# Will this change to a Trainium2 kernel pass its check?

The kernel runs 3 model parts in a row (pe, gru, lumina) on the 8 cores of one Trainium2 chip. It is written with Tile and Bass and kept as a source tree under src/, which a build step joins into one file. The check builds it, runs it in the instruction-level simulator with the race detector on, and compares the outputs with a reference. The source before the change passes.

## The change

~~~diff
--- a/src/common/banks.py
+++ b/src/common/banks.py
@@ -22,7 +22,8 @@
     ("gate_h", (4,), "gru", "gru", ()),
     ("state", (5, 6), "down", "gru", ()),
     ("warm_gru", (7,), "gru", "gru", ()),
-    ("late", (1, 3), "gru", "gru_out", ("gate_rx", "gate_z")),
+    ("shift", (7, 3), "gru", "gru", ("gate_z", "warm_gru")),
+    ("late", (1, 3), "gru", "gru_out", ("gate_rx", "gate_z", "shift")),
     ("norm_x", (0, 2), "gru_out", "l_in", ()),
     ("rows1_late", (5,), "gru_out", "l_in", ()),
     ("angles", (7,), "l_in", "l_in", ()),
--- a/src/common/consts.py
+++ b/src/common/consts.py
@@ -6,6 +6,7 @@
     ("k_minus", 1024, (P, P), BF, "start", "end"),
     ("k_neghalf", 3200, (P, 1), F32, "start", "end"),
     ("k_eps", 3232, (P, 2), F32, "start", "end"),
+    ("k_32th", 3968, (P, 1), BF, "start", "end"),
 )
 EPS_COLS = (1e-5, 1e-6)
 def tables():
@@ -23,6 +24,7 @@
     batch.load(nc.scalar, sb.k_mats[:, :, :].rearrange("p a b -> p (a b)"), packed[:, :])
     batch.load(nc.scalar, sb.k_minus[:, :], minus[:, :])
     nc.gpsimd.memset(sb.k_neghalf[:, :], -0.5)
+    nc.gpsimd.memset(sb.k_32th[:, :], 1 / 32)
     for i, eps in enumerate(EPS_COLS):
         inst = nc.gpsimd.memset(sb.k_eps[:, i : i + 1], eps)
     k.pool.chain(inst)
--- a/src/gru/layer.py
+++ b/src/gru/layer.py
@@ -1,5 +1,6 @@
 from src.common import banks, tables
 from src.common.lines import Batch
+from src.common.warm import warm
 from src.gru import load, output, state, steps
 def prefetch(k):
     up = k.up_done
@@ -19,9 +20,14 @@
         if c == 0:
             state.first(self.k, self.g, self.small, self.blank)
         self.last = mark
-def run(k, entry, start):
+def run(k, entry, start, fold):
     g, late = entry.g, output.Output(k, 2, 1, banks.of("late"))
-    steps.run(k, g, entry.last, {0: start, steps.STEPS - 1: late.seed})
+    def seed():
+        k.pe.after(k.act, fold.rows)
+        warm(k, banks.of("warm_gru"), 2)
+        late.seed()
+    fills = {s: fold.scale for s in range(1, 5)} | {5: fold.keep_shift}
+    steps.run(k, g, entry.last, {0: start, 4: fold.shift, 5: seed}, fills)
     tables.use(k, tables.ATTENTION)
     return g, late
 def early_rows(k, g):
--- a/src/gru/plan.py
+++ b/src/gru/plan.py
@@ -21,6 +21,6 @@
     ("g_n", A0 + 27392, (P, 192), F32, "gru", "gru"),
     ("g_t", A0 + 28160, (P, 192), F32, "gru", "gru"),
     ("g_y1", W_DN + 16384, (P, 2, 768), BF, "gru", "l_wo"),
-    ("g_yT", W_DN + 19456, (P, 6, 64), BF, "gru", "l_wo"),
+    ("g_yT", A0 + 17664, (P, 6, 64), BF, "gru", "l_wo"),
 )
 
--- a/src/gru/steps.py
+++ b/src/gru/steps.py
@@ -1,9 +1,8 @@
 from src.common import banks
 from src.common.names import ACT
-from src.common.warm import warm
 from src.gru import state
 from src.gru.config import EACH, FIRST_BLOCK, GROUPS, KC, SEQ, STEPS
-BANKS_RX, BANKS_Z, BANK_H, BANK_SPARE = banks.of("gate_rx"), banks.of("gate_z"), banks.of("gate_h"), banks.of("warm_gru")
+BANKS_RX, BANKS_Z, BANK_H = banks.of("gate_rx"), banks.of("gate_z"), banks.of("gate_h")
 GATES = {"r": slice(0, 1), "z": slice(1, 2), "n": slice(2, 3), "r n": slice(0, 3, 2)}
 FILL = ((5, 1), (7, 1))
 class Steps:
@@ -41,7 +40,7 @@
     for call in pieces[KC + 1 :]:
         call()
     return [*marks, of_state(k, g, s, "z", z, False)]
-def gates(k, g, s, marks):
+def gates(k, g, s, marks, fill):
     nc, sb = k.nc, k.sb
     rx, z, h = sb.bank(BANKS_RX[s // 2 % 2]), sb.bank(BANKS_Z[s // 2 % 2]), sb.bank(BANK_H)
     k.act.after(k.pe, marks[0])
@@ -50,6 +49,7 @@
     k.dve.after(k.pe, marks[1])
     k.dve.chain(nc.vector.tensor_mul(sb.g_t[:, :], sb.g_r[:, :], h[:, 0:EACH]))
     g.added[s] = k.dve.mark(nc.vector.tensor_add(sb.g_t[:, :], sb.g_t[:, :], rx[:, EACH : 2 * EACH]))
+    fill()
     k.act.after(k.pe, marks[2])
     k.act.after(k.dve, g.read.get(s - 1))
     sig_z = k.act.mark(nc.scalar.activation(out=sb.g_z[:, :], in_=z[:, 0:EACH], func=ACT.Sigmoid))
@@ -60,21 +60,19 @@
     zh = k.dve.mark(state.old(k, sb.g_zhb[:, :]))
     k.dve.after(k.act, tanh)
     return zh, k.dve.mark(state.minus_new(k, sb.g_nub[:, :]))
-def run(k, g, y_last, calls):
+def run(k, g, y_last, calls, fills):
     sb = k.sb
     for i in range(2):
         k.stream.wait(k.pe, f"g_w_in{i}")
     k.pe.after(k.dve, y_last)
     pieces = []
     for s in range(STEPS):
-        zh, new = gates(k, g, s, products(k, g, s))
+        zh, new = gates(k, g, s, products(k, g, s), fills.get(s, lambda: None))
         if s % 2 == 0 and s + 2 < STEPS:
             pieces = pair_pieces(k, s // 2 + 1)
         ahead, behind = FILL[s % 2]
         for call in pieces[:ahead]:
             call()
-        if not pieces:
-            warm(k, BANK_SPARE, 3 if s + 1 < STEPS else 2)
         if s in calls:
             calls[s]()
         state.turn(k, g, s + 1, zh, new, lambda: state.old(k, sb.g_zh[:, :]))
--- a/src/lumina/config.py
+++ b/src/lumina/config.py
@@ -8,6 +8,5 @@
 EPS = 1e-6
 SCALE = 0.125
 GRU_WIDTH = 768
-ORDER = tuple(range(12))
 SHIFT_A, GAIN_A, GATE_A, SHIFT_M, GAIN_M, GATE_M = range(6)
 
--- a/src/lumina/enter.py
+++ b/src/lumina/enter.py
@@ -1,8 +1,8 @@
 from src.common import banks, consts, norm, rope
 from src.common.lines import Batch
 from src.common.names import ACT, ALU, P
-from src.lumina import load, mod
-from src.lumina.config import EPS, GRU_WIDTH, ORDER, OWN, SHIFT_A, XC
+from src.lumina import load
+from src.lumina.config import EPS, GRU_WIDTH, OWN, XC
 BANK_ANGLES, BANKS_NORM = banks.of("angles"), banks.of("norm_x")
 def norm_and_send(k, g, late):
     nc, sb = k.nc, k.sb
@@ -39,17 +39,8 @@
     return angles.copied
 def blank(k):
     nc, sb = k.nc, k.sb
-    nc.vector.memset(sb.l_qa[64:128, :, :], 0.0)
-    nc.vector.memset(sb.l_ka[64:128, :, :], 1.0)
-    return k.dve.mark(nc.vector.memset(sb.l_va[:, :, :, :], 1.0))
-def spread(k, gains):
-    sb, marks = k.sb, []
-    k.act.after(k.dve, gains)
-    k.dve.after(k.dve, gains)
-    for i, c in enumerate(ORDER):
-        dst = sb.l_hT[:, c].rearrange("p (r t) -> p r t", t=32)
-        line = (k.dve, k.act, k.dve)[i % 3]
-        k.x.arrived(line, "nall")
-        marks.append((line, norm.affine(k, line, dst, sb.l_nall[:, :, c % XC], sb.l_g1[:, c : c + 1], mod.vector(k, SHIFT_A, c))))
-    return marks
+    k.pool.after(k.pe, k.down_done)
+    nc.gpsimd.memset(sb.l_qa[64:128, :, :], 0.0)
+    k.pool.chain(nc.gpsimd.memset(sb.l_ka[64:128, :, :], 1.0))
+    return k.pool.mark(nc.gpsimd.memset(sb.l_va[:, :, :, :], 1.0))
 
--- /dev/null
+++ b/src/lumina/fold.py
@@ -0,0 +1,51 @@
+from src.common import banks
+from src.common.names import ACT, ALU, P
+from src.lumina.config import KC, SHIFT_A, XC
+BANKS_SHIFT = banks.of("shift")
+PARTS = ((0, 384), (384, 192))
+class Fold:
+    def __init__(self, k):
+        self.k, self.scaled, self.folded, self.rows = k, [], [], 0
+        sb = k.sb
+        self.first = (sb.l_f0, sb.l_f1, sb.l_f2, sb.l_f3, sb.l_f4, sb.l_f5)
+    def ready(self, line):
+        for i in range(5):
+            self.k.stream.wait(line, f"l_qkv{i}")
+        line.after(self.k.dve, self.k.gains)
+    def scale(self):
+        k, c = self.k, len(self.scaled)
+        self.ready(k.act)
+        inst = k.nc.scalar.activation(out=self.first[c][:, :], in_=k.sb.l_w_qkv[:, c], func=ACT.Copy, scale=k.sb.l_g1[:, c : c + 1])
+        self.scaled.append(k.act.mark(inst))
+    def shift(self):
+        k, sb = self.k, self.k.sb
+        self.ready(k.pe)
+        for c in range(KC):
+            j = c % 4
+            lhs = sb.l_sh[:, c : c + 1].broadcast_to([P, 32])
+            for bank, (at, n) in zip(BANKS_SHIFT, PARTS):
+                out = sb.bank(bank)[32 * j : 32 * j + 32, 0:n]
+                inst = k.nc.tensor.matmul(out, lhsT=lhs, rhs=sb.l_w_qkv[:, c, at : at + n], start=c < 4, stop=c >= KC - 4, skip_group_check=True)
+        self.shifted = k.pe.mark(inst)
+    def keep_shift(self):
+        k = self.k
+        k.act.after(k.pe, self.shifted)
+        for bank, (at, n) in zip(BANKS_SHIFT, PARTS):
+            self.rows = k.act.mark(k.nc.scalar.copy(k.sb.l_brow[:, at : at + n], k.sb.bank(bank)[:, 0:n]))
+    def weights(self):
+        k, sb = self.k, self.k.sb
+        k.dve.after(k.pe, self.shifted)
+        for c in range(XC):
+            k.dve.after(k.act, self.scaled[c])
+            w = sb.l_w_qkv
+            inst = k.nc.vector.scalar_tensor_tensor(
+                out=w[:, c], in0=w[:, c + XC], scalar=sb.l_g1[:, c + XC : c + XC + 1], in1=self.first[c][:, :], op0=ALU.mult, op1=ALU.add
+            )
+            self.folded.append(k.dve.mark(inst))
+    def seed(self, out, at, n, turned):
+        k, sb = self.k, self.k.sb
+        k.pe.after(k.act, self.rows)
+        rows, by = sb.l_brow[:, at : at + n], sb.k_32th[:, :].broadcast_to([P, out.shape[1] if turned else P])
+        lhs, rhs = (rows, by) if turned else (by, rows)
+        k.nc.tensor.matmul(out, lhsT=lhs, rhs=rhs, start=True, stop=False, skip_group_check=True)
+
--- a/src/lumina/layer.py
+++ b/src/lumina/layer.py
@@ -1,4 +1,4 @@
-from src.lumina import attention, enter, load, mod, output, project
+from src.lumina import attention, enter, load, output, project
 def prefetch_early(k):
     for key, out, in_ in load.projection_weights(k):
         k.stream.push(key, out, in_, [(k.pe, k.up_done[7])])
@@ -10,8 +10,8 @@
         self.batch, self.mark = enter.load_angles(k), None
     def make(self, k):
         self.mark = enter.tables(k, self.batch)
-def project_heads(k, angles, ones):
-    return project.run(k, enter.spread(k, mod.gains(k)), angles, ones)
+def project_heads(k, fold, angles, ones):
+    return project.run(k, fold, angles, ones)
 def weigh_heads(k, turns, v):
     output.partials(k, attention.run(k, turns, v))
 def middle(k, x):
--- a/src/lumina/mod.py
+++ b/src/lumina/mod.py
@@ -1,6 +1,6 @@
 from src.common import banks, vectors
 from src.common.names import ACT, P
-from src.lumina.config import GAIN_A, GAIN_M, KC
+from src.lumina.config import GAIN_A, GAIN_M, KC, SHIFT_A
 BANK = banks.of("mod")
 def vector(k, which, c=0, count=1):
     at = KC * which + c
@@ -39,6 +39,7 @@
 def gains(k):
     nc, sb = k.nc, k.sb
     k.x.arrived(k.dve, "mod")
+    nc.vector.tensor_copy(sb.l_sh[:, :], vector(k, SHIFT_A, 0, KC))
     nc.vector.tensor_scalar_add(sb.l_g1[:, :], vector(k, GAIN_A, 0, KC), 1.0)
     return k.dve.mark(nc.vector.tensor_scalar_add(sb.l_g2[:, :], vector(k, GAIN_M, 0, KC), 1.0))
 
--- a/src/lumina/plan.py
+++ b/src/lumina/plan.py
@@ -1,5 +1,5 @@
 from src.common.names import BF, F32, P
-from src.pe.plan import A0
+from src.pe.plan import A0, W_DN
 W0 = 68608
 V0 = 4096
 L0, L1 = A0, A0 + 29184 + 18048
@@ -24,7 +24,15 @@
     ("l_cx", L0 + 1920, (P, 6, 32), F32, "l_in", "l_in"),
     ("l_sqx", L0 + 2688, (P, 6, 32), BF, "l_in", "l_in"),
     ("l_rx", L0 + 3072, (P, 2, 32), F32, "l_in", "l_in"),
-    ("l_nall", L0 + 7680, (P, 8, 6, 32), BF, "up", "l_in"),
+    ("l_nall", L0 + 7680, (P, 8, 6, 32), BF, "up", "l_qkv"),
+    ("l_sh", 3936, (P, 12), BF, "start", "end"),
+    ("l_brow", W0 + 22272, (P, 576), BF, "gru", "l_qkv"),
+    ("l_f0", L0 + 5120, (P, 576), F32, "gru", "l_in"),
+    ("l_f1", L0 + 10752, (P, 576), F32, "gru", "l_in"),
+    ("l_f2", L0 + 13056, (P, 576), F32, "gru", "l_in"),
+    ("l_f3", L0 + 15360, (P, 576), F32, "gru", "l_in"),
+    ("l_f4", L0 + 52480, (P, 576), F32, "gru", "l_in"),
+    ("l_f5", W0 + 19968, (P, 576), F32, "gru", "l_in"),
     ("l_xT", L1, (P, 6, 32), BF, "l_in", "l_wo"),
     ("l_angx", W0 + 84480, (P, 8, 2, 32, 2), BF, "gru", "l_in"),
     ("l_angn", W0 + 86528, (P, 2, 2, 32), BF, "gru", "l_in"),
@@ -32,16 +40,15 @@
     ("l_sinT", W0 + 87296, (P, 256), BF, "gru", "l_qkv"),
     ("l_recv", V0, (P, 8, 384), BF, "l_in", "l_down"),
     ("l_h2all", V0 + 6144, (P, 8, 12, 32), BF, "l_in", "l_ff"),
-    ("l_hT", V0 + 12288, (P, 12, 256), BF, "l_in", "l_qkv"),
     ("l_sq", V0 + 18432, (P, 3, 256), BF, "l_qkv", "l_qkv"),
     ("l_rs", V0 + 19968, (P, 3, 256), F32, "l_qkv", "l_qkv"),
     ("l_ln", V0 + 23040, (P, 3, 256), F32, "l_qkv", "l_qkv"),
     ("l_qg", V0 + 26112, (P, 3, 256), BF, "l_qkv", "l_qkv"),
     ("l_t1", V0 + 27648, (P, 3, 256), BF, "l_qkv", "l_qkv"),
     ("l_t2", V0 + 29184, (P, 3, 256), BF, "l_qkv", "l_qkv"),
-    ("l_qa", V0 + 30720, (P, 3, 256), BF, "l_in", "l_att"),
-    ("l_ka", V0 + 32256, (P, 3, 256), BF, "l_in", "l_att"),
-    ("l_va", V0 + 33792, (P, 2, 3, 128), BF, "l_in", "l_att"),
+    ("l_qa", W_DN + 19456, (P, 3, 256), BF, "gru", "l_att"),
+    ("l_ka", W_DN + 20992, (P, 3, 256), BF, "gru", "l_att"),
+    ("l_va", W_DN + 22528, (P, 2, 3, 128), BF, "gru", "l_att"),
     ("l_PT", V0 + 35328, (P, 3, 2, 256), BF, "l_att", "l_att"),
     ("l_lnr", V0 + 38400, (P, 2, 256), F32, "l_att", "l_att"),
     ("l_rl", V0 + 40448, (P, 2, 256), F32, "l_att", "l_att"),
--- a/src/lumina/project.py
+++ b/src/lumina/project.py
@@ -1,8 +1,7 @@
 from src.common import banks, consts, norm, rope, vectors
 from src.common.names import ACT, ALU, P
-from src.lumina.config import EPS, KC, ORDER, TOKENS
+from src.lumina.config import EPS, TOKENS, XC
 BANKS, BANKS_MEAN, BANKS_V = banks.of("pack"), banks.of("mean"), banks.of("l_v")
-LOADS = (("l_qkv0",), ("l_qkv1",), ("l_qkv2", "l_qkv3"))
 def packs(sb):
     low, high = slice(0, 64), slice(64, 128)
     return (
@@ -10,14 +9,17 @@
         ("lumina_gk", [(low, sb.l_ka[0:64, 0]), (high, sb.l_ka[0:64, 1])]),
         ("lumina_gqk", [(low, sb.l_qa[0:64, 2]), (high, sb.l_ka[0:64, 2])]),
     )
-def product(k, i, h):
+def seed(k, fold):
+    for i in range(3):
+        fold.seed(k.sb.bank(BANKS[i])[:, 0:TOKENS], i * P, P, True)
+    for t in range(2):
+        fold.seed(k.sb.bank(BANKS_V[t])[:, 0:192], 384, 192, False)
+def product(k, i, fold):
     nc, sb = k.nc, k.sb
     ps = sb.bank(BANKS[i])[:, 0:TOKENS]
-    for key in LOADS[i]:
-        k.stream.wait(k.pe, key)
-    for j, c in enumerate(ORDER):
-        k.pe.after(*h[j])
-        inst = nc.tensor.matmul(ps, lhsT=sb.l_w_qkv[:, c, i * P : (i + 1) * P], rhs=sb.l_hT[:, c], start=(j == 0), stop=(j == KC - 1))
+    for c in range(XC):
+        k.pe.after(k.dve, fold.folded[c])
+        inst = nc.tensor.matmul(ps, lhsT=sb.l_w_qkv[:, c, i * P : (i + 1) * P], rhs=sb.l_nall[:, :, c], start=False, stop=(c == XC - 1), skip_group_check=True)
     raw = k.pe.mark(inst)
     k.act.after(k.pe, raw)
     return raw, k.act.mark(nc.scalar.activation(out=sb.l_sq[:, i], in_=ps, func=ACT.Square))
@@ -30,33 +32,36 @@
     k.dve.after(k.pe, raw)
     k.dve.after(k.act, m)
     return k.dve.mark(nc.vector.scalar_tensor_tensor(out=sb.l_qg[:, i], in0=sb.bank(BANKS[i])[:, 0:TOKENS], scalar=vectors.col(k, gain), in1=sb.l_rs[:, i], op0=ALU.mult, op1=ALU.mult))
-def values(k, t, h):
+def values(k, t):
     nc, sb = k.nc, k.sb
     ps = sb.bank(BANKS_V[t])[:, 0:192]
-    k.stream.wait(k.pe, "l_qkv4")
-    for c in range(KC):
-        inst = nc.tensor.matmul(ps, lhsT=sb.l_hT[:, c, t * P : (t + 1) * P], rhs=sb.l_w_qkv[:, c, 384:576], start=(c == 0), stop=(c == KC - 1))
+    for c in range(XC):
+        for i in range(4):
+            rows = ps[32 * i : 32 * i + 32]
+            inst = nc.tensor.matmul(rows, lhsT=sb.l_nall[:, 4 * t + i, c], rhs=sb.l_w_qkv[:, c, 384:576], start=False, stop=(c == XC - 1), skip_group_check=True)
     k.act.after(k.pe, k.pe.mark(inst))
     for head in range(3):
         at = 64 * (head % 2)
         inst = nc.scalar.copy(sb.l_va[:, t, head, at : at + 64], ps[:, 64 * head : 64 * head + 64])
     return k.act.mark(inst)
-def run(k, h, tables, ones):
+def run(k, fold, tables, ones):
     sb = k.sb
     raws, squares, turns = {}, {}, {}
     plan = packs(sb)
     k.pe.after(k.act, tables)
-    raws[0], squares[0] = product(k, 0, h)
-    raws[1], squares[1] = product(k, 1, h)
+    seed(k, fold)
+    k.x.arrived(k.pe, "nall")
+    raws[0], squares[0] = product(k, 0, fold)
+    raws[1], squares[1] = product(k, 1, fold)
     normed = {0: head_norm(k, 0, raws[0], squares[0], plan[0][0])}
-    raws[2], squares[2] = product(k, 2, h)
+    raws[2], squares[2] = product(k, 2, fold)
     normed[1] = head_norm(k, 1, raws[1], squares[1], plan[1][0])
-    k.act.after(k.dve, ones)
-    values(k, 0, h)
+    k.act.after(k.pool, ones)
+    values(k, 0)
     normed[2] = head_norm(k, 2, raws[2], squares[2], plan[2][0])
     for i in range(3):
         if i == 1:
-            v = values(k, 1, h)
+            v = values(k, 1)
         k.dve.after(k.act, tables)
         turns[i] = rope.rotate(k, sb.l_qg[:, i], (k.dve, normed[i]), TOKENS, sb.l_cosT[:, :], sb.l_sinT[:, :], BANKS[i], (k.dve, normed[i]), sb.l_t1[:, i], sb.l_t2[:, i], plan[i][1])
     return turns, v
--- a/src/main.py
+++ b/src/main.py
@@ -17,6 +17,7 @@
         self.pool, self.sp = Line(tc, nc.gpsimd, "pool"), Line(tc, nc.sync, "sp")
         self.stream, self.x = Stream(tc, self.sp), Exchange(tc, nc)
         self.up_done, self.wo_done, self.down_done, self.cols, self.mod, self.norms, self.send_free = {}, 0, 0, 0, 0, None, 0
+        self.gains = 0
         self.sb = Arena(tc.nc, [*consts.ROWS, *vectors.ROWS, *pe_plan.ROWS, *gru_plan.ROWS, *lumina_plan.ROWS])
         consts.name_matrices(self.sb)
 def input_shard_spec():
--- a/src/pe/layer.py
+++ b/src/pe/layer.py
@@ -60,6 +60,7 @@
         k.x.departed(line, k.x.sent)
     gru_layer.prefetch(k)
     lumina_layer.prefetch_early(k)
+    k.gains = mod.gains(k)
     entry = gru_layer.Entry(k, gru_layer.small_loads(k, [(k.pe, k.wo_done)]))
     return mlp.down(k, act, x2_mark, entry.chunk), entry
 
--- a/src/schedule.py
+++ b/src/schedule.py
@@ -5,7 +5,7 @@
 from src.common.warm import warm
 from src.gru import layer as gru
 from src.gru.output import rows as rows_of
-from src.lumina import enter, plan
+from src.lumina import enter, fold, plan
 from src.lumina import layer as lumina
 from src.lumina import mlp as mlp_of_lumina
 from src.pe import layer as pe
@@ -18,10 +18,12 @@
     y0, y1, y2 = Rows(k, "y0", 160, 1024), Rows(k, "y1", 96, 768), Rows(k, "y2", 32, 1536)
     with passage(k, "trunk", plan.trunk_use(sb.rows), (), (y0, y1)):
         y, entry = pe.run(k)
-        angles = lumina.Angles(k)
-        g, late = gru.run(k, entry, lambda: lumina.prefetch_late(k))
+        angles, ones, folded = lumina.Angles(k), enter.blank(k), fold.Fold(k)
+        g, late = gru.run(k, entry, lambda: lumina.prefetch_late(k), folded)
         x = enter.norm_and_send(k, g, late)
-        ones = enter.blank(k)
+        folded.scale()
+        folded.scale()
+        folded.weights()
         last = rows_of(k, sb.l_xT[:, :, :], (k.dve, x), banks.of("rows1_late"), sb.g_y1[:, 1], k.act)
         wide, narrow = mlp.rows(k, y)
         k.pe.after(k.dve, narrow)
@@ -29,7 +31,7 @@
         k.x.arrived(k.pool, "nall")
         y0.send(k, 0, 128, sb.pe_y0n[:, 0], (k.act, wide))
         y0.send(k, 128, 32, sb.pe_y0n[0:32, 1], (k.dve, narrow))
-        turns, v = lumina.project_heads(k, angles.mark, ones)
+        turns, v = lumina.project_heads(k, folded, angles.mark, ones)
         y1.send(k, 64, 32, sb.g_y1[0:32, 1], (k.act, last))
         y1.send(k, 0, 64, sb.g_y1[0:64, 0], gru.early_rows(k, g))
     with passage(k, "heads", plan.HEADS_USE):
~~~

## Review

The diff moves l_qa, l_ka, l_va, g_yT and adds l_sh, l_brow, l_f0 to l_f5 in the plan files, and k_32th in src/common/consts.py. The first question is how src/lumina/plan.py places its rows, with which phases and which offsets, and which neighbours lie beside the new tiles.

~~~text
$ cat -n src/lumina/plan.py | sed -n '1,80p'
1	from src.common.names import BF, F32, P
2	from src.pe.plan import A0
3	W0 = 68608
4	V0 = 4096
5	L0, L1 = A0, A0 + 29184 + 18048
6	ROWS = (
7	    ("l_w_qkv", W0, (P, 12, 576), BF, "down", "l_qkv"),
8	    ("l_w_o", W0 + 13824, (P, 2, 1536), BF, "down", "l_wo"),
9	    ("l_w_mod0", A0 + 29184, (P, 12, 640), BF, "wo", "wo"),
10	    ("l_w_mod3", A0 + 44544, (P, 12, 128), BF, "wo", "wo"),
11	    ("l_w_mod1", 4096, (P, 12, 256), BF, "att", "wo"),
12	    ("l_w_mod2", A0 + 20736, (P, 12, 128), BF, "wo", "wo"),
13	    ("l_w_gate", W0 + 47616, (P, 12, 512), BF, "gru", "l_ff"),
14	    ("l_w_up", W0 + 59904, (P, 12, 512), BF, "gru", "l_ff"),
15	    ("l_w_down", W0 + 72192, (P, 4, 1536), BF, "gru", "l_down"),
16	    ("l_silu", 3264, (P, 12), BF, "start", "wo"),
17	    ("l_modown", 3296, (P, 9), F32, "start", "gru"),
18	    ("l_mod", 3360, (P, 8, 9), F32, "start", "end"),
19	    ("l_g1", 3648, (P, 12), F32, "start", "end"),
20	    ("l_g2", 3712, (P, 12), F32, "start", "end"),
21	    ("l_th", 3776, (P, 12), F32, "start", "gru"),
22	    ("l_c0", 3872, (P, 12), F32, "start", "gru"),
23	    ("l_nT", L0 + 1536, (P, 6, 32), BF, "l_in", "l_in"),
24	    ("l_cx", L0 + 1920, (P, 6, 32), F32, "l_in", "l_in"),
25	    ("l_sqx", L0 + 2688, (P, 6, 32), BF, "l_in", "l_in"),
26	    ("l_rx", L0 + 3072, (P, 2, 32), F32, "l_in", "l_in"),
27	    ("l_nall", L0 + 7680, (P, 8, 6, 32), BF, "up", "l_in"),
28	    ("l_xT", L1, (P, 6, 32), BF, "l_in", "l_wo"),
29	    ("l_angx", W0 + 84480, (P, 8, 2, 32, 2), BF, "gru", "l_in"),
30	    ("l_angn", W0 + 86528, (P, 2, 2, 32), BF, "gru", "l_in"),
31	    ("l_cosT", W0 + 86784, (P, 256), BF, "gru", "l_qkv"),
32	    ("l_sinT", W0 + 87296, (P, 256), BF, "gru", "l_qkv"),
33	    ("l_recv", V0, (P, 8, 384), BF, "l_in", "l_down"),
34	    ("l_h2all", V0 + 6144, (P, 8, 12, 32), BF, "l_in", "l_ff"),
35	    ("l_hT", V0 + 12288, (P, 12, 256), BF, "l_in", "l_qkv"),
36	    ("l_sq", V0 + 18432, (P, 3, 256), BF, "l_qkv", "l_qkv"),
37	    ("l_rs", V0 + 19968, (P, 3, 256), F32, "l_qkv", "l_qkv"),
38	    ("l_ln", V0 + 23040, (P, 3, 256), F32, "l_qkv", "l_qkv"),
39	    ("l_qg", V0 + 26112, (P, 3, 256), BF, "l_qkv", "l_qkv"),
40	    ("l_t1", V0 + 27648, (P, 3, 256), BF, "l_qkv", "l_qkv"),
41	    ("l_t2", V0 + 29184, (P, 3, 256), BF, "l_qkv", "l_qkv"),
42	    ("l_qa", V0 + 30720, (P, 3, 256), BF, "l_in", "l_att"),
43	    ("l_ka", V0 + 32256, (P, 3, 256), BF, "l_in", "l_att"),
44	    ("l_va", V0 + 33792, (P, 2, 3, 128), BF, "l_in", "l_att"),
45	    ("l_PT", V0 + 35328, (P, 3, 2, 256), BF, "l_att", "l_att"),
46	    ("l_lnr", V0 + 38400, (P, 2, 256), F32, "l_att", "l_att"),
47	    ("l_rl", V0 + 40448, (P, 2, 256), F32, "l_att", "l_att"),
48	    ("l_m2", V0 + 42496, (P, 6), BF, "l_att", "l_att"),
49	    ("l_mix", V0 + 42528, (P, 2, 256), BF, "l_att", "l_wo"),
50	    ("l_send", V0 + 43552, (P, 8, 12, 32), BF, "l_wo", "l_down"),
51	    ("l_x2", V0 + 18432, (P, 12, 32), F32, "l_wo", "l_down"),
52	    ("l_x2b", V0 + 19968, (P, 12, 32), BF, "l_wo", "l_wo"),
53	    ("l_c", V0 + 20736, (P, 12, 32), F32, "l_wo", "l_wo"),
54	    ("l_sq2", V0 + 22272, (P, 12, 32), BF, "l_wo", "l_wo"),
55	    ("l_rstd", V0 + 23040, (P, 2, 32), F32, "l_wo", "l_wo"),
56	    ("l_h2", V0 + 23296, (P, 12, 32), BF, "l_wo", "l_wo"),
57	    ("l_hid", V0 + 24064, (P, 4, 256), BF, "l_ff", "l_down"),
58	    ("l_sg", V0 + 26112, (P, 2, 256), F32, "l_ff", "l_ff"),
59	    ("l_c2", V0 + 28160, (P, 12, 32), F32, "l_down", "l_down"),
60	    ("l_y", V0 + 29696, (P, 12, 32), BF, "l_down", "end"),
61	    ("l_yn", V0 + 30464, (32, 1536), BF, "l_down", "end"),
62	)
63	AFTER_TRUNK = ("l_recv", "l_h2all", "l_PT", "l_lnr", "l_rl", "l_m2", "l_mix", "l_send", "l_x2", "l_x2b", "l_c", "l_sq2", "l_rstd", "l_h2", "l_hid", "l_sg", "l_c2", "l_y", "l_yn")
64	def trunk_use(rows):
65	    return [row[0] for row in rows if row[0] not in AFTER_TRUNK]
66	HEADS_USE = ("k_mats", "k_minus", "l_qa", "l_ka", "l_va", "l_m2", "l_PT", "l_lnr", "l_rl", "l_mix", "l_w_o", "l_send", "l_recv")
67	MIDDLE_USE = ("k_mats", "k_eps", "l_mod", "l_g2", "l_recv", "l_x2", "l_xT", "l_x2b", "l_c", "l_sq2", "l_rstd", "l_h2", "l_h2all")
68	TAIL_USE = (
69	    "k_mats", "l_mod", "l_recv", "l_x2", "l_h2all", "l_w_gate", "l_w_up", "l_w_down", "l_sg", "l_hid", "l_send", "l_c2", "l_y", "l_yn",
70	)
~~~

Rows of src/lumina/plan.py such as l_w_qkv, l_nall and l_recv give offsets relative to W0, A0 and V0; the values of A0 and W_DN were not shown. The diff imports both from src/pe/plan.py. Where does each lie in absolute bytes, and which trunk tiles overlap the new homes of l_qa, l_ka, l_va and l_f0 to l_f5?

~~~text
$ cat -n src/pe/plan.py | sed -n '1,80p'
1	from src.common.names import BF, F32, P
2	W_QKV, W_O, W_UP, W_DN, A0 = 4096, 10240, 26624, 92160, 157696
3	X_TILES = W_DN + 45056
4	DN_HEAD = 16
5	ROWS = (
6	    ("w_qkv", W_QKV, (P, 3, 8, P), BF, "start", "qkv"),
7	    ("w_o", W_O, (P, 8, 1024), BF, "start", "wo"),
8	    ("w_up", W_UP, (P, 8, 8, 512), BF, "start", "up"),
9	    ("w_dn", W_DN, (P, DN_HEAD, 1024), BF, "start", "down"),
10	    ("w_dn_tail", W_DN + DN_HEAD * 2048, (P, 32 - DN_HEAD, 1024), BF, "att", "down"),
11	    ("pe_x", X_TILES, (P, 10, 1024), BF, "start", "qkv"),
12	    ("pe_hT", A0, (P, 8, 1280), BF, "start", "qkv"),
13	    ("pe_hn", W_DN + 32768, (P, 4, 1024), BF, "start", "qkv"),
14	    ("pe_qb", A0 + 24576, (P, 2, 512), BF, "start", "qkv"),
15	    ("pe_t1", A0 + 26624, (P, 2, 512), BF, "start", "qkv"),
16	    ("pe_t2", W_DN + 40960, (P, 2, 512), BF, "start", "qkv"),
17	    ("pe_cvb", A0 + 28672, (P, P), F32, "start", "qkv"),
18	    ("pe_qa", A0 + 29184, (P, 2, 1280), BF, "start", "att"),
19	    ("pe_ka", A0 + 34304, (P, 2, 1280), BF, "start", "att"),
20	    ("pe_va", A0 + 39424, (P, 10, 256), BF, "start", "att"),
21	    ("pe_cosT", A0 + 44544, (P, 1280), BF, "start", "qkv"),
22	    ("pe_sinT", A0 + 47104, (P, 1280), BF, "start", "qkv"),
23	    ("pe_mixall", A0 + 49664, (P, 8, 160), BF, "start", "wo"),
24	    ("v_bqkv", A0 + 53504, (1, 3, P), BF, "start", "qkv"),
25	    ("pe_angn", A0 + 52224, (P, 2, 10, 32), BF, "start", "qkv"),
26	    ("pe_angx", W_DN + 43008, (P, 8, 2, 32, 2), BF, "start", "qkv"),
27	    ("pe_PT0", A0, (P, 10, 512), BF, "att", "att"),
28	    ("pe_PT1", A0 + 10240, (P, 10, 512), BF, "att", "att"),
29	    ("pe_m2", A0 + 20480, (P, 2, 4, 2), F32, "att", "att"),
30	    ("pe_m1", A0 + 20608, (P, 2, 4), BF, "att", "att"),
31	    ("pe_ln", A0 + 20672, (P, 512), F32, "att", "att"),
32	    ("pe_rl", A0 + 22720, (P, 512), F32, "att", "att"),
33	    ("pe_mix", A0 + 24768, (P, 8, 160), BF, "att", "wo"),
34	    ("pe_xo", A0 + 44544, (P, 2, 1024), BF, "att", "att"),
35	    ("pe_xT", A0 + 52224, (P, 8, 160), BF, "att", "wo"),
36	    ("pe_x2", A0, (P, 8, 160), F32, "wo", "down"),
37	    ("pe_x2b", A0 + 5120, (P, 8, 160), BF, "wo", "wo"),
38	    ("pe_c", A0 + 7680, (P, 8, 160), F32, "wo", "wo"),
39	    ("pe_sq", A0 + 12800, (P, 8, 160), BF, "wo", "wo"),
40	    ("pe_h2", A0 + 15360, (P, 8, 160), BF, "wo", "up"),
41	    ("pe_rstd", A0 + 17920, (P, 2, 160), F32, "wo", "wo"),
42	    ("pe_hid", A0 + 29184, (P, 32, 160), BF, "up", "down"),
43	    ("pe_y0", A0 + 19200, (P, 8, 160), BF, "down", "l_in"),
44	    ("pe_y0n", A0 + 21760, (P, 2, 1024), BF, "down", "l_qkv"),
45	)
~~~

The same question for the GRU rows, which the diff edits by moving g_yT: which offsets do the g_ tiles hold while the phase gru runs, and do any of them overlap l_f0 to l_f5, l_qa, l_ka, l_va or the new g_yT?

~~~text
$ cat -n src/gru/plan.py | sed -n '1,40p'
1	from src.common.names import BF, F32, P
2	from src.pe.plan import A0, W_DN
3	W0 = 4096
4	G0 = A0 + 29184 + 10240
5	ROWS = (
6	    ("g_w_in", W0, (P, 6, 2304), BF, "down", "gru"),
7	    ("g_w_back", W0 + 27648, (P, 6, 2304), BF, "down", "gru"),
8	    ("g_w_o", W0 + 55296, (P, 6, 768), BF, "down", "l_wo"),
9	    ("g_h", G0, (P, 192), F32, "down", "gru"),
10	    ("g_hs", G0 + 768, (P, 192), F32, "gru", "gru"),
11	    ("g_hb", G0 + 1536, (P, 192), BF, "down", "gru"),
12	    ("g_hT", G0 + 1920, (P, 6, 7, 32), BF, "down", "l_wo"),
13	    ("g_zh", G0 + 4608, (P, 192), F32, "gru", "gru"),
14	    ("g_nu", G0 + 5376, (P, 192), F32, "gru", "gru"),
15	    ("g_zhb", G0 + 6144, (P, 192), BF, "gru", "gru"),
16	    ("g_nub", G0 + 6528, (P, 192), BF, "gru", "gru"),
17	    ("g_b_in", G0 + 6912, (1, 2304), BF, "down", "gru"),
18	    ("g_b_o", G0 + 11520, (1, 768), BF, "down", "l_wo"),
19	    ("g_r", A0 + 25856, (P, 192), F32, "gru", "gru"),
20	    ("g_z", A0 + 26624, (P, 192), F32, "gru", "gru"),
21	    ("g_n", A0 + 27392, (P, 192), F32, "gru", "gru"),
22	    ("g_t", A0 + 28160, (P, 192), F32, "gru", "gru"),
23	    ("g_y1", W_DN + 16384, (P, 2, 768), BF, "gru", "l_wo"),
24	    ("g_yT", W_DN + 19456, (P, 6, 64), BF, "gru", "l_wo"),
25	)
~~~

Absolute bytes: l_f5 is 88576 to 90880, l_brow ends at 92032 before W_DN 92160; l_va ends at 116224, where l_w_gate begins; g_yT follows l_f3 at A0+17664. No live overlap shows there. Open hazards: the l_v and pack banks seeded early, banks 7 and 3 of shift, pool ordering of l_qa, l_ka and l_va, the stream wait on ACT, gains moved early, bytes 3936 and 3968. Which banks do pack, mean, l_v and the late ones share?

~~~text
$ cat -n src/common/banks.py | sed -n '1,75p'
1	from src.common.stages import STAGES
2	ROWS = (
3	    ("tile", (0, 1), "start", "qkv", ()),
4	    ("q", (2,), "start", "qkv", ()),
5	    ("k", (3,), "start", "qkv", ()),
6	    ("pair", (4, 5), "start", "qkv", ()),
7	    ("v", (6,), "start", "qkv", ()),
8	    ("spare", (7,), "start", "qkv", ()),
9	    ("max", (0, 1, 2, 3), "qkv", "att", ("tile", "q", "k")),
10	    ("score", (4, 5), "att", "att", ()),
11	    ("out", (6, 7), "att", "att", ()),
12	    ("own", (2, 3), "wo", "wo", ()),
13	    ("wo", (0, 1, 2, 3), "wo", "wo", ("own",)),
14	    ("norm", (4, 5), "wo", "wo", ()),
15	    ("mod", (7,), "wo", "up", ()),
16	    ("warm_wo", (6,), "wo", "wo", ()),
17	    ("up", (0, 1, 2, 3, 6, 7, 4, 5), "up", "up", ("mod",)),
18	    ("down", (0, 1, 2, 3), "down", "down", ()),
19	    ("rows0", (4, 7), "gru_out", "gru_out", ()),
20	    ("gate_rx", (0, 1), "gru", "gru", ()),
21	    ("gate_z", (2, 3), "gru", "gru", ()),
22	    ("gate_h", (4,), "gru", "gru", ()),
23	    ("state", (5, 6), "down", "gru", ()),
24	    ("warm_gru", (7,), "gru", "gru", ()),
25	    ("late", (1, 3), "gru", "gru_out", ("gate_rx", "gate_z")),
26	    ("norm_x", (0, 2), "gru_out", "l_in", ()),
27	    ("rows1_late", (5,), "gru_out", "l_in", ()),
28	    ("angles", (7,), "l_in", "l_in", ()),
29	    ("pack", (0, 1, 2), "l_qkv", "l_qkv", ()),
30	    ("mean", (3, 4, 5), "l_qkv", "l_qkv", ()),
31	    ("rows1_early", (3, 4), "l_qkv", "l_qkv", ("mean",)),
32	    ("l_v", (6, 7), "l_qkv", "l_qkv", ()),
33	    ("l_score", (0, 1, 2), "l_att", "l_att", ()),
34	    ("l_max", (3, 4, 5), "l_att", "l_att", ()),
35	    ("l_out", (3, 4, 5), "l_att", "l_att", ("l_max",)),
36	    ("l_row", (6, 7), "l_att", "l_att", ()),
37	    ("warm_att", (7,), "l_att", "l_att", ("l_row",)),
38	    ("part", (0, 1, 2, 6), "l_wo", "l_wo", ()),
39	    ("sum", (7, 0), "l_wo", "l_wo", ("part",)),
40	    ("l_norm", (3, 4), "l_wo", "l_wo", ()),
41	    ("warm_wo2", (5,), "l_wo", "l_wo", ()),
42	    ("gate", (0, 2), "l_ff", "l_ff", ()),
43	    ("gated", (1, 6), "l_ff", "l_ff", ()),
44	    ("part2", (3, 4, 5, 7), "l_down", "l_down", ()),
45	    ("sum2", (0, 6), "l_down", "l_down", ()),
46	    ("rows2", (1, 2), "l_down", "l_down", ()),
47	)
48	def checked(rows):
49	    stage, table = STAGES.index, {}
50	    for i, (name, banks, first, last, _) in enumerate(rows):
51	        for other, others, a, b, _ in rows[:i]:
52	            meet = stage(first) <= stage(b) and stage(a) <= stage(last) and set(banks) & set(others)
53	            assert not meet or other in rows[i][4], (other, name)
54	        table[name] = banks
55	    return table
56	TABLE = checked(ROWS)
57	def of(name):
58	    banks = TABLE[name]
59	    return banks[0] if len(banks) == 1 else banks
~~~

Bytes 3936 (l_sh) and 3968 (k_32th) remain open. The same look follows names of the diff: who defines or calls down_done, gains, stream push and wait, after, warm and STEPS in src?

~~~text
$ grep -rnE 'def (after|wait|push|mark|chain|arrived|warm|gains)|down_done|mod\.gains|^STEPS|"v_|k\.x\.(arrived|sent|departed)|pool\.after|pe_y0b|norms|"mod"|F32, "start", "end"|W_VEC|, 3[0-9]{3},|collect|self\.(seen|known|done)' src
src/main.py:19:        self.up_done, self.wo_done, self.down_done, self.cols, self.mod, self.norms, self.send_free = {}, 0, 0, 0, 0, None, 0
src/pe/first.py:49:    k.norms, p.last, p.angles = n, marks[2][2], angles.copied
src/pe/norm.py:19:    k.pool.after(k.dve, s.stats[t])
src/pe/output.py:27:        k.x.arrived(k.pe, f"mix{j}")
src/pe/layer.py:42:    k.x.arrived(k.sp, "mix2")
src/pe/layer.py:60:        k.x.departed(line, k.x.sent)
src/pe/mlp.py:47:    k.down_done = k.pe.n
src/pe/plan.py:24:    ("v_bqkv", A0 + 53504, (1, 3, P), BF, "start", "qkv"),
src/pe/attention.py:64:        k.pool.after(k.dve, s.divided[job])
src/gru/config.py:1:STEPS, SEQ, UNITS = 6, 16, 768
src/gru/layer.py:12:        k.pool.after(line, mark)
src/schedule.py:29:        k.x.arrived(k.pool, "nall")
src/schedule.py:41:        k.x.arrived(k.sp, "h2b")
src/schedule.py:48:        k.x.departed(k.pool, k.x.sent)
src/common/warm.py:1:def warm(k, bank, count):
src/common/banks.py:15:    ("mod", (7,), "wo", "up", ()),
src/common/banks.py:17:    ("up", (0, 1, 2, 3, 6, 7, 4, 5), "up", "up", ("mod",)),
src/common/lines.py:6:        self.seen = {}
src/common/lines.py:7:    def mark(self, inst):
src/common/lines.py:11:    def chain(self, inst):
src/common/lines.py:15:    def after(self, line, value):
src/common/lines.py:16:        if value and self.seen.get(line.name, 0) < value:
src/common/lines.py:18:            self.seen[line.name] = value
src/common/stream.py:8:    def push(self, key, out, in_, free=(), most=LANES):
src/common/stream.py:21:    def wait(self, line, key):
src/common/stream.py:25:    def arrived(self, line, i):
src/common/results.py:10:            k.pool.after(line, mark)
src/common/results.py:13:    def arrived(self, k, line):
src/common/results.py:15:            k.x.arrived(line, key)
src/common/consts.py:7:    ("k_neghalf", 3200, (P, 1), F32, "start", "end"),
src/common/consts.py:8:    ("k_eps", 3232, (P, 2), F32, "start", "end"),
src/common/rope.py:7:        k.pool.after(k.pe, self.turned)
src/common/vectors.py:16:    ("v_rows", 1792, (P, P), BF, "start", "att"),
src/common/vectors.py:17:    ("v_cols", 2048, (P, P), F32, "start", "end"),
src/common/vectors.py:18:    ("v_bols", 2560, (P, 8), F32, "start", "end"),
src/common/vectors.py:19:    ("v_bdls", 2592, (P, 8), F32, "start", "end"),
src/common/vectors.py:20:    ("v_ba", 2624, (P, 8), BF, "start", "end"),
src/common/vectors.py:21:    ("v_ga", 1536, (P, 8), BF, "start", "end"),
src/common/vectors.py:22:    ("v_gaf", 1568, (P, 8), F32, "start", "end"),
src/common/vectors.py:23:    ("v_cqk", 2656, (P, 2), F32, "start", "end"),
(72 lines in all)
~~~

The bank table shows l_v on 6 and 7, mean on 3 to 5 and pack on 0 to 2, so no bank of the early seeds meets mean; earlier readers of 0, 1, 2 and 7 stay open. STEPS is 6, so step 4 and 5 use gate_z bank 2 and shift may take bank 3. What do mark, chain and after in src/common/lines.py guarantee?

~~~text
$ cat -n src/common/lines.py | sed -n '1,60p'
1	class Line:
2	    def __init__(self, tc, engine, name):
3	        self.e, self.name = engine, name
4	        self.sem = tc.alloc_semaphore(f"line_{name}")
5	        self.n = 0
6	        self.seen = {}
7	    def mark(self, inst):
8	        inst.then_inc(self.sem, 1)
9	        self.n += 1
10	        return self.n
11	    def chain(self, inst):
12	        value = self.mark(inst)
13	        self.after(self, value)
14	        return value
15	    def after(self, line, value):
16	        if value and self.seen.get(line.name, 0) < value:
17	            self.e.wait_ge(line.sem, value)
18	            self.seen[line.name] = value
19	class Batch:
20	    def __init__(self, tc, name):
21	        self.name, self.sem, self.n = name, tc.alloc_semaphore(f"batch_{name}"), 0
22	    def load(self, engine, out, in_):
23	        engine.dma_start(out=out, in_=in_).then_inc(self.sem, 16)
24	        self.n += 16
25	        return self
26	    def done(self, line):
27	        if line.seen.get(self.name, 0) < self.n:
28	            line.e.wait_ge(self.sem, self.n)
29	            line.seen[self.name] = self.n
~~~

Lines 7-18: mark counts one per marked instruction, after waits for the count on the line semaphore, chain adds a wait of the engine on itself. That leaves open whether PE has any wait that covers the Pool memset of k_32th from src/common/consts.py. Where are the constants made and who waits on k.pool or its counts?

~~~text
$ grep -rnE 'consts\.|\(k\.pool,|k\.pool\.(mark|chain|n\b)|k_minus|k_neghalf|k_eps|k\.norms|mod\.|down_done|g_yT|pe_y0\b' src
src/main.py:19:        self.up_done, self.wo_done, self.down_done, self.cols, self.mod, self.norms, self.send_free = {}, 0, 0, 0, 0, None, 0
src/main.py:20:        self.sb = Arena(tc.nc, [*consts.ROWS, *vectors.ROWS, *pe_plan.ROWS, *gru_plan.ROWS, *lumina_plan.ROWS])
src/main.py:21:        consts.name_matrices(self.sb)
src/pe/first.py:10:    k.pool.chain(nc.gpsimd.memset(sb.pe_va[:, :, 64:192], 1.0))
src/pe/first.py:11:    k.pool.chain(nc.gpsimd.memset(sb.pe_qa[64:128, :, :], 0.0))
src/pe/first.py:12:    return k.pool.chain(nc.gpsimd.memset(sb.pe_ka[64:128, :, :], 1.0))
src/pe/first.py:18:    loads.consts.done(k.pe)
src/pe/first.py:49:    k.norms, p.last, p.angles = n, marks[2][2], angles.copied
src/pe/norm.py:20:    k.pool.chain(nc.gpsimd.tensor_scalar_add(rs, sb.v_mv[:, slot, 1:2], EPS))
src/pe/norm.py:21:    s.roots[t] = k.pool.mark(consts.inverse_root(k, rs, 1))
src/pe/norm.py:24:    k.dve.after(k.pool, s.roots[t])
src/pe/output.py:22:    k.dve.after(k.pool, k.cols)
src/pe/output.py:47:        consts.eps(k, EPS), BANKS_NORM, sb.pe_h2[:, :, :], lambda i: vectors.col(k, "pe_g_m", i), lambda i: vectors.col(k, "pe_b_m", i), idle,
src/pe/layer.py:19:    consts.load(k, loads.consts)
src/pe/layer.py:34:    silu = mod.condition(k, (k.pool, k.cols))
src/pe/layer.py:50:            mod.columns(k, silu, (6, 7))
src/pe/layer.py:53:            k.mod = mod.columns(k, silu, (0, 1, 2, 3, 4, 5, 8))
src/pe/layer.py:57:    act, x2_mark = mlp.up(k, h2, (mod.BANK, mod.send(k, k.mod, h2)))
src/pe/mlp.py:44:            nc.vector.scalar_tensor_tensor(out=sb.pe_y0[:, m], in0=ps, scalar=vectors.col(k, "pe_ls_m", m), in1=sb.pe_x2[:, m], op0=ALU.mult, op1=ALU.add)
src/pe/mlp.py:47:    k.down_done = k.pe.n
src/pe/mlp.py:54:        nc.tensor.transpose(a[:, m * P : (m + 1) * P], sb.pe_y0[:, m, 0:P], sb.k_ident[:, :])
src/pe/mlp.py:55:        inst = nc.tensor.transpose(b[:, m * P : (m + 1) * P], sb.pe_y0[:, m, P:OWN], sb.k_ident[:, :])
src/pe/plan.py:43:    ("pe_y0", A0 + 19200, (P, 8, 160), BF, "down", "l_in"),
src/pe/attention.py:70:    k.pe.after(k.pool, p.blank)
src/gru/output.py:12:            rhs = sb.pe_y0[:, m, x0 : x0 + self.n]
src/gru/layer.py:32:    mark = k.act.mark(k.nc.scalar.copy(sb.g_yT[:, :, :], early.banks[0]))
src/gru/layer.py:33:    return k.act, output.rows(k, sb.g_yT[:, :, :], (k.act, mark), bank_rows, sb.g_y1[:, 0], k.act)
src/gru/state.py:28:    k.act.after(k.pool, blank)
src/gru/state.py:29:    k.dve.after(k.pool, blank)
src/gru/state.py:32:    return k.pool.chain(k.nc.gpsimd.memset(k.sb.g_hT[:, :, :, :], 0.0))
src/gru/state.py:38:    marks = turn_part(k, sb.g_nub, sb.k_minus[:, :], parity, False, True)
src/gru/plan.py:24:    ("g_yT", W_DN + 19456, (P, 6, 64), BF, "gru", "l_wo"),
src/gru/steps.py:22:    calls = [lambda c=c: by_gate(k, sb.pe_y0[:, c, x0 : x0 + 2 * SEQ], sb.g_w_in[:, c], gates, out, c == 0, False) for c in range(KC)]
src/schedule.py:29:        k.x.arrived(k.pool, "nall")
src/schedule.py:48:        k.x.departed(k.pool, k.x.sent)
src/common/consts.py:6:    ("k_minus", 1024, (P, P), BF, "start", "end"),
src/common/consts.py:7:    ("k_neghalf", 3200, (P, 1), F32, "start", "end"),
src/common/consts.py:8:    ("k_eps", 3232, (P, 2), F32, "start", "end"),
src/common/consts.py:24:    batch.load(nc.scalar, sb.k_minus[:, :], minus[:, :])
src/common/consts.py:25:    nc.gpsimd.memset(sb.k_neghalf[:, :], -0.5)
(65 lines in all)
~~~

PE waits for Pool's blank mark at src/pe/attention.py:70, and src/pe/first.py:10-12 chain later Pool memsets than src/common/consts.py:25, so the k_32th memset precedes that mark if src/pe/layer.py calls them in that order. The same file holds the hunk that moves gains ahead of down. In what order are constants, blank, mod, prefetch, gains and down issued?

~~~text
$ cat -n src/pe/layer.py | sed -n '12,66p'
12	        tc = k.tc
13	        self.early, self.late, self.consts, self.qkv = (Batch(tc, n) for n in ("early", "late", "consts", "qkv"))
14	        self.angles, self.own = Batch(tc, "angles"), Batch(tc, "own")
15	        self.x = [Batch(tc, f"x{t}") for t in range(TILES)]
16	def start(k):
17	    loads = Loads(k)
18	    load.x_tiles(k, loads.x)
19	    consts.load(k, loads.consts)
20	    load.projection_weights(k, loads.qkv)
21	    vectors.load_early(k, loads.early)
22	    load.angles(k, loads.angles)
23	    vectors.load_late(k, loads.late)
24	    return loads
25	def run(k):
26	    nc, sb = k.nc, k.sb
27	    loads = start(k)
28	    loads.x[TILES - 1].done(k.sp)
29	    for key, out, in_ in (*load.output_weights(k), *load.up_weights(k), *load.down_weights(k)[:4]):
30	        k.stream.push(key, out, in_)
31	    projected, s = first.run(k, loads)
32	    k.pe.after(k.act, projected.angles)
33	    k.cols = vectors.turn(k, loads.late, project.BANK_SPARE)
34	    silu = mod.condition(k, (k.pool, k.cols))
35	    attention.run(k, projected, s)
36	    k.sp.after(k.dve, projected.turns[2, 0].done)
37	    load.own_rows(k, loads.own)
38	    for key, out, in_ in (*load.down_weights(k)[4:], *lumina_load.mod_weights(k)[:1]):
39	        k.stream.push(key, out, in_)
40	    warm(k, attention.BANKS_SCORE[1], 12)
41	    mod_loads = lumina_load.mod_weights(k)
42	    k.x.arrived(k.sp, "mix2")
43	    for (key, out, in_), free in zip(mod_loads[1:3], ((k.pe, s.weighed[2, 1, 9]), (k.dve, s.divided[2, 1]))):
44	        k.stream.push(key, out, in_, [free])
45	    x_mark = output.own_transposed(k, loads.own, (s.max_ring.read[s.max_ring.count - 1],) * 2)
46	    k.stream.push(*mod_loads[3], [(k.dve, x_mark)])
47	    def idle(i):
48	        if i == 0:
49	            k.pe.after(k.dve, s.divided[2, 1])
50	            mod.columns(k, silu, (6, 7))
51	            warm(k, banks.of("warm_wo"), 4)
52	        else:
53	            k.mod = mod.columns(k, silu, (0, 1, 2, 3, 4, 5, 8))
54	            warm(k, banks.of("warm_wo"), 4)
55	    h2 = output.run(k, x_mark, s, idle)
56	    tables.use(k, tables.GELU)
57	    act, x2_mark = mlp.up(k, h2, (mod.BANK, mod.send(k, k.mod, h2)))
58	    tables.use(k, tables.GATES)
59	    for line in (k.act, k.dve):
60	        k.x.departed(line, k.x.sent)
61	    gru_layer.prefetch(k)
62	    lumina_layer.prefetch_early(k)
63	    entry = gru_layer.Entry(k, gru_layer.small_loads(k, [(k.pe, k.wo_done)]))
64	    return mlp.down(k, act, x2_mark, entry.chunk), entry
~~~

consts.load stands at line 19, before first.run at line 31, so the Pool memset of k_32th precedes the chained memsets. Prefetches are pushed at lines 61 and 62, ahead of down. Fold.ready now makes ACT wait for l_qkv0 to l_qkv4 in the GRU. Can those stream counts be met by other increments, or stand behind something that needs ACT?

~~~text
$ cat -n src/common/stream.py | sed -n '1,40p'
1	LANES = 6
2	class Stream:
3	    def __init__(self, tc, sp):
4	        self.sp = sp
5	        self.sems = [tc.alloc_semaphore(f"stream_{i}") for i in range(LANES)]
6	        self.count = 0
7	        self.at = {}
8	    def push(self, key, out, in_, free=(), most=LANES):
9	        i, lane = self.count, self.count % LANES
10	        if i >= most:
11	            self.arrived(self.sp, i - most)
12	        for line, mark in free:
13	            self.sp.after(line, mark)
14	        self.sp.e.dma_start(out=out, in_=in_).then_inc(self.sems[lane], 16)
15	        self.at[key] = i
16	        self.count += 1
17	    def pieces(self, key, parts, free=(), most=LANES):
18	        for i, (out, in_) in enumerate(parts):
19	            self.push((key, i), out, in_, free, most)
20	        self.at[key] = self.count - 1, len(parts)
21	    def wait(self, line, key):
22	        last, count = self.at[key] if isinstance(self.at[key], tuple) else (self.at[key], 1)
23	        for i in range(max(last - count + 1, last - LANES + 1), last + 1):
24	            self.arrived(line, i)
25	    def arrived(self, line, i):
26	        lane, value = i % LANES, 16 * (i // LANES + 1)
27	        name = f"stream_{lane}"
28	        if line.seen.get(name, 0) < value:
29	            line.e.wait_ge(self.sems[lane], value)
30	            line.seen[name] = value
~~~

Each lane count is unique and l_qkv is pushed at src/pe/layer.py:62, before the GRU, so those waits have no ACT work of the GRU ahead. The early seed overwrites banks 0 and 2 of norm_x, 1 of late and 7 of angles, without the old waits on spread. Which engines read these banks last in src/lumina/enter.py, and which mark is returned?

~~~text
$ cat -n src/lumina/enter.py | sed -n '6,56p'
6	BANK_ANGLES, BANKS_NORM = banks.of("angles"), banks.of("norm_x")
7	def norm_and_send(k, g, late):
8	    nc, sb = k.nc, k.sb
9	    parts, n = [], OWN
10	    for i in range(2):
11	        chunks = slice(3 * i, 3 * i + 3)
12	        k.dve.after(k.pe, late.add(g, i))
13	        x = k.dve.mark(nc.vector.tensor_copy(sb.l_xT[:, chunks], late.banks[i]))
14	        parts += [(sb.l_xT[:, c], k.dve, x) for c in range(3 * i, 3 * i + 3)]
15	    row = lambda ap: ap.unsqueeze(1).broadcast_to([P, XC, n])
16	    k.dve.after(k.pe, norm.sums(k, parts, BANKS_NORM[0], n))
17	    k.dve.after(k.dve, x)
18	    mean = row(sb.bank(BANKS_NORM[0])[:, 0:n])
19	    centred = k.dve.mark(nc.vector.scalar_tensor_tensor(out=sb.l_cx[:, :, :], in0=mean, scalar=-1.0 / GRU_WIDTH, in1=sb.l_xT[:, :, :], op0=ALU.mult, op1=ALU.add))
20	    k.act.after(k.dve, centred)
21	    squared = k.act.mark(nc.scalar.activation(out=sb.l_sqx[:, :, :], in_=sb.l_cx[:, :, :], func=ACT.Square))
22	    total = norm.sums(k, [(sb.l_sqx[:, c], k.act, squared) for c in range(XC)], BANKS_NORM[1], n)
23	    root = norm.root(k, BANKS_NORM[1], n, total, GRU_WIDTH, consts.eps(k, EPS), sb.l_rx[:, 1], sb.l_rx[:, 0])
24	    k.dve.after(k.act, root)
25	    k.dve.after(k.dve, centred)
26	    k.pool.after(k.dve, k.dve.mark(nc.vector.tensor_mul(sb.l_nT[:, :, :], sb.l_cx[:, :, :], row(sb.l_rx[:, 0]))))
27	    k.x.gather("nall", sb.l_nall[:, :, :, :].rearrange("p r c t -> p r (c t)"), sb.l_nT[:, :, :].rearrange("p c t -> p (c t)"), (k.pool, "mod"))
28	    return x
29	def load_angles(k):
30	    batch = Batch(k.tc, "l_angles")
31	    k.pool.after(k.pe, k.down_done)
32	    load.angles(k, batch)
33	    return batch
34	def tables(k, batch):
35	    sb = k.sb
36	    batch.done(k.pool)
37	    angles = rope.Tables(sb.l_angx, BANK_ANGLES)
38	    angles.add(k, [(sb.l_angn[:, i], out[:, :].rearrange("p (c s b) -> p s c b", s=2, b=16)) for i, out in enumerate((sb.l_cosT, sb.l_sinT))])
39	    return angles.copied
40	def blank(k):
41	    nc, sb = k.nc, k.sb
42	    nc.vector.memset(sb.l_qa[64:128, :, :], 0.0)
43	    nc.vector.memset(sb.l_ka[64:128, :, :], 1.0)
44	    return k.dve.mark(nc.vector.memset(sb.l_va[:, :, :, :], 1.0))
45	def spread(k, gains):
46	    sb, marks = k.sb, []
47	    k.act.after(k.dve, gains)
48	    k.dve.after(k.dve, gains)
49	    for i, c in enumerate(ORDER):
50	        dst = sb.l_hT[:, c].rearrange("p (r t) -> p r t", t=32)
51	        line = (k.dve, k.act, k.dve)[i % 3]
52	        k.x.arrived(line, "nall")
53	        marks.append((line, norm.affine(k, line, dst, sb.l_nall[:, :, c % XC], sb.l_g1[:, c : c + 1], mod.vector(k, SHIFT_A, c))))
54	    return marks
~~~

Bank 0 is read by centred, which ACT's squared and so the second sums follow; late's banks are copied under x. Bank 2 has norm.root as reader; PE's wait for the ACT mark angles.copied covers that read if the mark comes after root. Where is angles.make called and copied set, and who holds bytes 3936 to 3970, who reads l_qa and l_ka, and which matmuls use rows at 32 or a strided right side?

~~~text
$ grep -rnE 'angles\.make|self\.copied|rhs=sb\.l_h2all|", 3[89][0-9][0-9]|l_qa|l_ka|32 \* .*:|EACH \*|tile_position|norm_and_send\(|def root|nc\.scalar\.activation\(out=root|skip_group_check' src
src/pe/norm.py:7:        self.stats, self.roots, self.rows, self.turned, self.copied = {}, {}, {}, {}, {}
src/gru/output.py:13:            k.nc.tensor.matmul(chunk[m], lhsT=sb.k_ident[:, :], rhs=rhs, start=m % self.each == 0, stop=False, skip_group_check=True)
src/gru/output.py:16:            k.nc.tensor.matmul(chunk[m], lhsT=lhs, rhs=sb.k_ones[0:1, 0 : self.n], start=False, stop=False, skip_group_check=True)
src/gru/output.py:35:            inst = self.k.nc.tensor.matmul(out[:, PAIR * pair : PAIR * (pair + 1)], lhsT=lhs, rhs=rhs, start=False, stop=c == KC - 1, skip_group_check=True)
src/gru/state.py:10:    flags = dict(start=first, stop=last, skip_group_check=True)
src/gru/steps.py:14:    n = EACH * len(range(3)[cols])
src/gru/steps.py:17:        rhs = gate[:, cols, EACH * j : EACH * (j + 1)]
src/gru/steps.py:18:        inst = k.nc.tensor.matmul(out[32 * j : 32 * j + 32, 0:n], lhsT=lhs, rhs=rhs, start=start, stop=stop, skip_group_check=True)
src/gru/load.py:18:            batch.load(nc.gpsimd, sb.g_hb[at : at + 16, :], ins["gru_h0"][:, EACH * j : EACH * (j + 1)])
src/schedule.py:23:        x = enter.norm_and_send(k, g, late)
src/schedule.py:28:        angles.make(k)
src/common/norm.py:12:def root(k, bank, n, mark, width, eps, ln, rstd):
src/common/rope.py:4:        self.wide, self.bank, self.turned, self.copied = wide, bank, 0, 0
src/common/rope.py:14:        k.pe.after(k.act, self.copied)
src/common/rope.py:24:            self.copied = k.act.mark(nc.scalar.copy(out, cols.rearrange("p (t c b) -> p t c b", c=8, b=16)))
src/common/vectors.py:26:    ("v_rs", 3840, (P, 3), F32, "start", "end"),
src/lumina/mlp.py:16:            inst = nc.tensor.matmul(gate, lhsT=sb.l_w_gate[:, c, j * P : (j + 1) * P], rhs=sb.l_h2all[:, :, c], start=(c == 0), stop=(c == KC - 1))
src/lumina/mlp.py:22:            inst = nc.tensor.matmul(up, lhsT=sb.l_w_up[:, c, j * P : (j + 1) * P], rhs=sb.l_h2all[:, :, c], start=(c == 0), stop=(c == KC - 1))
src/lumina/project.py:9:        ("lumina_gq", [(low, sb.l_qa[0:64, 0]), (high, sb.l_qa[0:64, 1])]),
src/lumina/project.py:10:        ("lumina_gk", [(low, sb.l_ka[0:64, 0]), (high, sb.l_ka[0:64, 1])]),
src/lumina/project.py:11:        ("lumina_gqk", [(low, sb.l_qa[0:64, 2]), (high, sb.l_ka[0:64, 2])]),
src/lumina/plan.py:22:    ("l_c0", 3872, (P, 12), F32, "start", "gru"),
src/lumina/plan.py:42:    ("l_qa", V0 + 30720, (P, 3, 256), BF, "l_in", "l_att"),
src/lumina/plan.py:43:    ("l_ka", V0 + 32256, (P, 3, 256), BF, "l_in", "l_att"),
src/lumina/plan.py:66:HEADS_USE = ("k_mats", "k_minus", "l_qa", "l_ka", "l_va", "l_m2", "l_PT", "l_lnr", "l_rl", "l_mix", "l_w_o", "l_send", "l_recv")
src/lumina/enter.py:7:def norm_and_send(k, g, late):
src/lumina/enter.py:42:    nc.vector.memset(sb.l_qa[64:128, :, :], 0.0)
src/lumina/enter.py:43:    nc.vector.memset(sb.l_ka[64:128, :, :], 1.0)
src/lumina/attention.py:14:            inst = nc.tensor.matmul(ps[:, t * TOKENS : (t + 1) * TOKENS], lhsT=sb.l_qa[:, h, t * P : (t + 1) * P], rhs=sb.l_ka[:, h], start=True, stop=True)
src/lumina/attention.py:19:        rows[h] = softmax.max_rows(k, sb.l_m2[:, 2 * h : 2 * h + 2], maxima[h], TILES, ring, sb.l_qa[64:65, h], k.act)
src/lumina/attention.py:24:            inst = nc.tensor.matmul(ps[:, t * TOKENS : (t + 1) * TOKENS], lhsT=sb.l_ka[:, h, t * P : (t + 1) * P], rhs=sb.l_qa[:, h], start=True, stop=True)
~~~

src/schedule.py:23 puts root before angles.make at 28, and rope.py:24 marks copied on ACT, so PE follows bank 2's reader. Printed rows leave 3936 to 3970 free; GRU steps.py:18 also writes 32-row groups. The new Pool memsets of k_32th and l_qa carry no mark while src/pe/first.py:10-12 chains each. Does a later mark on one engine cover earlier unmarked writes there?

~~~text
$ grep -rnE 'in[ -]order|program order|out[ -]of[ -]order|same[ -]engine|retire|race detector|happens[ -]before|pipelin(e|ing).*(write|semaphore)|start=True|zero region' docs
(library or docs, not printed)
~~~

The documentation pages showed that start clears has_written bits per bank and 32-partition quadrant, so the interleaved groups of shift are sound. For raw Bass they say that issue order leaves Pool's cores unordered among themselves: a Pool instruction has to wait on a semaphore before it reads partitions that another of those cores wrote in the Pool instruction before it. The existing constants use that form too, which weighs toward safe without proof. Does the changed kernel pass the check?

## Verdict

1. The change folds the gain into l_w_qkv, keeps the shift terms in l_brow and seeds PSUM with them early, blanks on Pool and moves tiles.
2. Memory: l_f5 88576-90880 and l_brow to 92032 stay below W_DN 92160. l_va ends at 116224, where l_w_gate starts. l_f3 ends at A0+17664, where g_yT starts, ending before pe_y0 at A0+19200. The w_dn overlap waits on down_done.
3. Banks: spread's waits used to precede products. Now PE follows angles.copied, an ACT mark issued after norm.root (schedule.py:23, 28; rope.py:24), covering bank 2. Bank 0 is covered through centred and squared, late through x. Mean uses 3 to 5, so the seeds in 0 to 2, 6 and 7 survive. Bank 3 at step 4 is free of gate_z's current pair, bank 2.
4. Stream waits: l_qkv is pushed before the GRU (pe/layer.py:62), with a distinct count per lane (stream.py:25-30). Gains waits for mod, sent at line 57.
5. Arithmetic: four quadrant groups, each cleared alone, sum through 1/32 to the full shift term. Folded weights follow shifted and scaled.
6. Weightiest risk: Pool's unmarked memsets of l_qa and k_32th under later marks. The Pool memsets of src/pe/first.py:10-12 are chained, and PE waits at attention.py:70 and through ACT. The coverage stays open, likely safe. Exchange internals, the unread parts of steps.py and bf16 rounding also stay open, likely harmless.

Forecast: passes.

## The check

~~~text
tile_stack_pe_gru_lumina.py: 47 modules, 1933 lines
Relative error of output 0 in the simulator: 2.944e-03
Relative error of output 1 in the simulator: 4.073e-03
Relative error of output 2 in the simulator: 4.553e-03
1 passed
~~~

## What the pass rests on

The kernel passed, with relative errors up to 4.553e-03. The new shift borrows banks 7 and 3, which warm and late.seed write right after ACT's keep_shift reads them in step 5. Does the wait of PE on fold.rows in src/gru/layer.py carry that safety alone, or does some other wait already order those accesses?

In step 5 ACT's keep_shift copies the shift sums from banks 7 and 3 into l_brow. The nested seed in src/gru/layer.py then makes PE wait for fold.rows before warm writes bank 7 and late.seed writes bank 3. Without that wait PE likely has only step 5's products ahead, which need nothing from those copies, so its matmuls can overwrite the banks while ACT still has to read them. The race detector should report the PE write against the ACT read.

~~~diff
--- a/src/gru/layer.py
+++ b/src/gru/layer.py
@@ -23,7 +23,6 @@
 def run(k, entry, start, fold):
     g, late = entry.g, output.Output(k, 2, 1, banks.of("late"))
     def seed():
-        k.pe.after(k.act, fold.rows)
         warm(k, banks.of("warm_gru"), 2)
         late.seed()
     fills = {s: fold.scale for s in range(1, 5)} | {5: fold.keep_shift}
~~~

Data race: the race detector likely raises RaceCondition on bank 7, or on bank 3, between a PE matmul of warm or late.seed and the ACT copy of keep_shift into l_brow.

~~~text
tile_stack_pe_gru_lumina.py: 47 modules, 1932 lines
E   concourse.bass_interp.WorkerRaceCondition: Worker process crashed during simulation: 1 (exit code 1), 2 (exit code 1), 3 (exit code 1), 4 (exit code 1), 5 (exit code 1), 6 (exit code 1), 7 (exit code 1), 8 (exit code 1)
E   Worker 1 raised bass_rust.PsumBankConflict: PSUM bank conflict (core 0): PE WRITE(psum_banks) and the earlier Activation READ(psum_banks) both use PSUM bank 7, partitions 0-31, and nothing orders them: the earlier instruction is Activation instruction #172 and engine PE is only synchronized with Activation instructions through #170. Two engines may not access one 2048-byte PSUM bank within the same 32-partition quadrant at the same time, reads included and whether or not their bytes overlap (here partitions 0-127 on Activation and 0-127 on PE): the bank is one single-ported RAM per partition and the hardware does not arbitrate. On trn2 the NEFF runs to completion and NRT reports TRAINIUM_NC_ERROR_TYPE_PSUM_COLLISION (NRT_EXEC_COMPLETED_WITH_ERR, code 1004), a colliding read can return corrupted data and a colliding Activation or DVE write is mostly dropped; measured for every pairing of a PE write, an Activation read or write and a DVE read or write in one block, clean across quadrants and across banks. Order the two with a semaphore wait, or put them on different banks. (neuron-
E   Prior Instruction I-3417 : ACT TensorCopy out=[dt.bfloat16@timed_kernel/l_brow_197_set:[[576, 128], [1, 384]]] in=[dt.float32@psum_banks_set+3584:[[4096, 128], [1, 384]]]  update:S[line_act]++1 layer=timed_kernel
E   Current Instruction I-3428 :  PE Matmult out=[dt.float32@psum_banks_set+3584:[[4096, 128], [1, 512]]] in=[dt.bfloat16@timed_kernel/k_mats_101_set:[[512, 128], [1, 512]], dt.bfloat16@timed_kernel/k_mats_101_set:[[512, 128], [1, 128]]] start_tensor_calc=True stop_tensor_calc=True tile_size=(128, 128) tile_position=(0, 0)  layer=timed_kernel
E   Prior READ AP: PhysicalAccessPattern(ap=[[4096, 128], [1, 384]], offset=3584, dtype=dt.float32, dynamic_ap_info=None, memref='psum_banks', memsetref='psum_banks_set', shape_register=None, bass_ap=None)
E   Current WRITE AP: PhysicalAccessPattern(ap=[[4096, 128], [1, 512]], offset=3584, dtype=dt.float32, dynamic_ap_info=None, memref='psum_banks', memsetref='psum_banks_set', shape_register=None, bass_ap=None)
E   Prior Instruction Traceback:
E     File "test_sim_stack_pe_gru_lumina.py", line 1161, in test_tile_stack_pe_gru_lumina
E       _rtest()
E     File "test_sim_stack_pe_gru_lumina.py", line 867, in test_tile_stack_pe_gru_lumina
E       _ret = tile_stack_pe_gru_lumina_kernel(tc, ins, outs)
E     File "src/main.py:36, in tile_stack_pe_gru_lumina_kernel
E       schedule__run(k)
E     File "src/schedule.py:15, in schedule__run
E       schedule__stages(k)
E     File "src/schedule.py:22, in schedule__stages
E       g, late = gru_layer__run(k, entry, lambda: lumina_layer__prefetch_late(k), folded)
E     File "src/gru/layer.py:29, in gru_layer__run
E       gru_steps__run(k, g, entry.last, {0: start, 4: fold.shift, 5: seed}, fills)
E     File "src/gru/steps.py:70, in gru_steps__run
E       zh, new = gru_steps__gates(k, g, s, gru_steps__products(k, g, s), fills.get(s, lambda: None))
E     File "src/gru/steps.py:52, in gru_steps__gates
E       fill()
E     File "src/lumina/fold.py:34, in keep_shift
E       self.rows = k.act.mark(k.nc.scalar.copy(k.sb.l_brow[:, at : at + n], k.sb.bank(bank)[:, 0:n]))
E   Current Instruction Traceback:
E     File "test_sim_stack_pe_gru_lumina.py", line 1161, in test_tile_stack_pe_gru_lumina
E       _rtest()
E     File "test_sim_stack_pe_gru_lumina.py", line 867, in test_tile_stack_pe_gru_lumina
E       _ret = tile_stack_pe_gru_lumina_kernel(tc, ins, outs)
E     File "src/main.py:36, in tile_stack_pe_gru_lumina_kernel
E       schedule__run(k)
E     File "src/schedule.py:15, in schedule__run
E       schedule__stages(k)
E     File "src/schedule.py:22, in schedule__stages
E       g, late = gru_layer__run(k, entry, lambda: lumina_layer__prefetch_late(k), folded)
E     File "src/gru/layer.py:29, in gru_layer__run
E       gru_steps__run(k, g, entry.last, {0: start, 4: fold.shift, 5: seed}, fills)
E     File "src/gru/steps.py:77, in gru_steps__run
E       calls[s]()
...
E       common_warm__warm(k, common_banks__of("warm_gru"), 2)
E     File "src/common/warm.py:4, in common_warm__warm
E       k.nc.tensor.matmul(k.sb.bank(bank), lhsT=k.sb.k_ident[:, :], rhs=rhs, start=True, stop=True)
E   (The other workers' errors are in this exception's `raised`, and on stderr.)
1 failed
~~~

## Why

In step 5, keep_shift in src/lumina/fold.py has ACT copy bank 7 and then bank 3 into l_brow, and fold.rows holds the mark of the second copy. The nested seed in src/gru/layer.py makes PE wait for that mark before warm writes bank 7 and late.seed runs. With only that wait removed, the run failed with PsumBankConflict on bank 7: PE was synchronized with ACT through #170, while the copy that read the bank was #172. The runs do not isolate bank 3, the tile moves, the early PSUM seeds or the unmarked Pool memsets.

To carry away: in these runs PE's reuse of bank 7 after ACT's copy held with PE waiting on fold.rows and failed without that wait; src/common/rope.py:14 likewise has PE wait on the mark of ACT's copies.

Read before the verdict: src/lumina/plan.py:1-80, src/pe/plan.py:1-80, src/gru/plan.py:1-40, src/common/banks.py:1-75, src/common/lines.py:1-60, src/pe/layer.py:12-66, src/common/stream.py:1-40, src/lumina/enter.py:6-56.
